# Will this change to a Trainium2 kernel pass its check?

The kernel runs 3 model parts in a row (w2v, aftf, olmo1) on the 8 cores of one Trainium2 chip. It is written with Tile and Bass and kept as a source tree under src/, which a build step joins into one file. The check builds it, runs it in the instruction-level simulator with the race detector on, and compares the outputs with a reference. The source before the change passes.

## The change

~~~diff
--- a/src/aftf/load.py
+++ b/src/aftf/load.py
@@ -27,5 +27,5 @@
     return [blocked(K, "wdn2", "aftf_w_mdown")]
 def late(K):
     t, src = K.A["wo2"], K.ins["aftf_w_o"][:, :].rearrange("(k p) n -> p k n", p=128)
-    return [(t, t[:, :, c : c + 512], src[:, :, c : c + 512]) for c in (0, 512)]
+    return [(t, t[:, k : k + 4, :], src[:, k : k + 4, :]) for k in (0, 4)]
 
--- a/src/aftf/plan.py
+++ b/src/aftf/plan.py
@@ -6,8 +6,8 @@
     "wq2": (22 * KB, (128, 8, 128), BF16, 6, 10),
     "wk2": (24 * KB, (128, 8, 128), BF16, 6, 10),
     "wv2": (20 * KB, (128, 8, 128), BF16, 6, 10),
-    "wup2": (26 * KB, (128, 8, 512), BF16, 3, 14),
-    "wdn2": (34 * KB, (128, 4, 1024), BF16, 6, 14),
+    "wup2": (26 * KB, (128, 8, 512), BF16, 12, 14),
+    "wdn2": (34 * KB, (128, 4, 1024), BF16, 12, 14),
     "wo2": (165 * KB, (128, 8, 1024), BF16, 9, 12),
     "x1_s": (123 * KB + 512, (128, 8, 64), BF16, 8, 10),
     "x1_d": (135 * KB, (128, 8, 512), BF16, 7, 10),
--- a/src/common/project.py
+++ b/src/common/project.py
@@ -39,7 +39,7 @@
     with section(K, "bias_" + p.x) as s:
         s.pool.tick(K.nc.gpsimd.tensor_tensor(out=x[:, :], in0=x[:, :], in1=after[0 : p.T, :], op=ALU.add))
         s.last(s.pool, x, after)
-def columns(K, p):
+def columns(K, p, loads=()):
     nc, a, T = K.nc, K.A, p.T
     z, h, vec = a[p.z], a[p.h], a[p.vec]
     with section(K, "columns_" + p.h) as s:
@@ -48,7 +48,10 @@
             for i, k in enumerate(chunks):
                 x = z[p.at : p.at + T, :].rearrange("p (f k) -> p f k", k=8)[:, :, k]
                 step = nc.tensor.transpose(ps[:, T * i : T * i + T], x, a["ident"][p.at : p.at + T, p.at : p.at + T])
-            clock.wait(s.pe.tick(step))
+            full = s.pe.tick(step)
+            clock.wait(full)
+            if half:
+                K.stream.put(K, s, loads, full)
             for i, k in enumerate(chunks):
                 g, b = vec[:, p.gain + k : p.gain + k + 1], vec[:, p.bias + k : p.bias + k + 1]
                 out, in_ = h[:, k, :], ps[:, T * i : T * i + T]
--- a/src/olmo1/fold.py
+++ b/src/olmo1/fold.py
@@ -1,38 +1,19 @@
 from src.common.section import section
 from src.common.types import ALU
-class Fold:
-    def __init__(self, K, c):
-        self.K, self.c, self.i, self.scaled, self.added = K, c, 0, [], []
-        self.todo = [(w, k) for w in ("up", "gate") for k in range(8)]
-    def into(self, s):
-        self.s = s
-    def step(self):
-        if self.i < len(self.todo):
-            self.scaled.append(self.scale(*self.todo[self.i]))
-        if 0 < self.i <= len(self.todo):
-            self.add(*self.todo[self.i - 1])
-        self.i += 1
-    def scale(self, w, k):
-        s, a, nc = self.s, self.K.A, self.K.nc
-        high, g, t = a[f"{w}{self.c}1"], a["vec3"], a[f"ft{self.c}{self.i % 3}"]
-        s.last(s.dve, high, g, t)
-        s.dve.wait(*self.added[-2:-1])
-        return s.dve.tick(nc.vector.tensor_scalar(out=t[:, :], in0=high[:, k, :], scalar1=g[:, 8 + k : 9 + k], scalar2=None, op0=ALU.mult))
-    def add(self, w, k):
-        s, a, nc = self.s, self.K.A, self.K.nc
-        low, g, t = a[f"{w}{self.c}0"], a["vec3"], a[f"ft{self.c}{(self.i - 1) % 3}"]
-        s.dve.wait(self.scaled[self.i - 1])
-        s.last(s.dve, low, g, t)
-        w_, gain = low[:, k, :], g[:, k : k + 1]
-        step = nc.vector.scalar_tensor_tensor(out=w_, in0=w_, scalar=gain, in1=t[:, :], op0=ALU.mult, op1=ALU.add)
-        self.added.append(s.dve.tick(step))
-def steps(K, fold, n=None):
-    left = len(fold.todo) + 1 - fold.i
-    n = left if n is None else min(n, left)
-    if not n:
-        return
-    with section(K, f"fold{fold.c}{fold.i}") as s:
-        fold.into(s)
-        for _ in range(n):
-            fold.step()
+def run(K, w, half):
+    nc, a, added = K.nc, K.A, []
+    low, high, g = a[f"{w}_l{half}"], a[f"{w}_h{half}"], a["vec3"]
+    def scale(i):
+        k, t = 4 * half + i, a[f"ft{i % 2}"]
+        s.dve.wait(*added[i - 2 : i - 1] if i > 1 else ())
+        return s.dve.tick(nc.vector.tensor_scalar(out=t[:, :], in0=high[:, i, :], scalar1=g[:, 8 + k : 9 + k], scalar2=None, op0=ALU.mult))
+    with section(K, f"fold_{w}{half}") as s:
+        scaled = scale(0)
+        for i in range(4):
+            then = scale(i + 1) if i < 3 else None
+            s.dve.wait(scaled)
+            x, gain = low[:, i, :], g[:, 4 * half + i : 4 * half + i + 1]
+            added.append(s.dve.tick(nc.vector.scalar_tensor_tensor(out=x, in0=x, scalar=gain, in1=a[f"ft{i % 2}"][:, :], op0=ALU.mult, op1=ALU.add)))
+            scaled = then
+        s.last(s.dve, low, high, g, a["ft0"], a["ft1"])
 
--- a/src/olmo1/gateup.py
+++ b/src/olmo1/gateup.py
@@ -9,8 +9,8 @@
             ps, sg = a.pair[j], a[f"sg{j}"]
             for i, w in enumerate(("gate", "up")):
                 for c in range(8):
-                    piece = a[f"{w}{half}0"]
-                    lhsT = piece[:, c, :].rearrange("p (m j) -> p m j", j=4)[:, :, 2 * (q % 2) + j]
+                    piece = a[f"{w}_l{c // 4}"]
+                    lhsT = piece[:, c % 4, 512 * half : 512 * half + 512].rearrange("p (m j) -> p m j", j=4)[:, :, 2 * (q % 2) + j]
                     s.last(s.pe, piece)
                     step = nc.tensor.matmul(ps[:, i, 0:256], lhsT=lhsT, rhs=z[:, :, 32 * c : 32 * c + 32], start=c == 0, stop=c == 7)
                 full = s.pe.tick(step)
--- a/src/olmo1/load.py
+++ b/src/olmo1/load.py
@@ -6,9 +6,10 @@
 def gate_up(K, *names):
     loads = []
     for n in names:
-        c, h, src = int(n[-2]), int(n[-1]), K.ins["olmo1_w_" + n[:-2]]
-        rows = src[1024 * h : 1024 * h + 1024, 512 * c : 512 * c + 512]
-        loads.append((K.A[n], K.A[n][:, :, :], rows.rearrange("(p k) n -> p k n", k=8)))
+        w, h, k = n[:-3], "lh".index(n[-2]), 4 * int(n[-1])
+        rows = K.ins["olmo1_w_" + w][1024 * h : 1024 * h + 1024, :].rearrange("(p k) n -> p k n", k=8)
+        for c in range(k, k + 4, 2):
+            loads.append((K.A[n], K.A[n][:, c - k : c - k + 2, :], rows[:, c : c + 2, :]))
     return loads
 def down(K, *names):
     loads = []
--- a/src/olmo1/plan.py
+++ b/src/olmo1/plan.py
@@ -1,13 +1,11 @@
 from src.common.types import BF16, F32
 KB = 1024
-AT = {"gate00": 0, "gate01": 8, "up00": 46, "up01": 54, "gate10": 16, "gate11": 86, "up10": 8, "up11": 54}
-SPAN = {"gate00": (3, 15), "up00": (3, 15), "gate01": (3, 6), "up01": (3, 6), "gate10": (13, 16), "up10": (8, 16), "gate11": (13, 16), "up11": (8, 16)}
-DOWN = {"dn00": (70, 13), "dn01": (78, 13), "dn10": (165, 16), "dn11": (26, 16)}
+AT = {"gate_l0": (0, 3, 16), "gate_l1": (8, 4, 16), "up_l0": (46, 3, 16), "up_l1": (54, 3, 16), "up_h0": (26, 3, 6), "up_h1": (34, 6, 6), "gate_h0": (86, 13, 15), "gate_h1": (70, 13, 15)}
+DOWN = {"dn00": (70, 16), "dn01": (78, 13), "dn10": (165, 16), "dn11": (26, 16)}
 PLAN = {
-    **{n: (o * KB, (128, 8, 512), BF16, *SPAN[n]) for n, o in AT.items()},
+    **{n: (o * KB, (128, 4, 1024), BF16, since, until) for n, (o, since, until) in AT.items()},
     **{n: (o * KB, (128, 2, 2048), BF16, since, 17) for n, (o, since) in DOWN.items()},
-    **{f"ft0{i}": ((16 + i) * KB, (128, 512), BF16, 6, 12) for i in range(3)},
-    **{f"ft1{i}": ((102 + i) * KB, (128, 512), BF16, 9, 16) for i in range(3)},
+    **{f"ft{i}": ((16 + 2 * i) * KB, (128, 1024), BF16, 6, 15) for i in range(2)},
     "z3_s": (67 * KB, (128, 8, 32), BF16, 15, 16),
     "z3_d": (135 * KB, (128, 8, 256), BF16, 11, 16),
     **{f"hid3_s{q}": ((62 + q) * KB, (128, 2, 256), BF16, 16, 17) for q in range(4)},
--- a/src/schedule.py
+++ b/src/schedule.py
@@ -38,7 +38,7 @@
         rest = qkv.Rest(K, load.project(K) + load.kept(K) + load.up(K) + load.down(K) + load.after(K) + olmo1_load.vectors(K))
         attend.steps(K, both, 12, rest, head=lambda s: w2v_enter.tiles(K, s))
         scatter(K, "mixA_d", "mixA_s")
-        attend.steps(K, both, 3, rest, kept=attend.FLIPS, loads={0: aftf_load.up(K) + olmo1_load.gate_up(K, "up00", "up01")})
+        attend.steps(K, both, 3, rest, kept=attend.FLIPS, loads={0: olmo1_load.gate_up(K, "up_l0", "up_h0", "up_l1", "gate_l0")})
         project.matmuls(K, A)
         project.statistics(K, A)
         aftf_load.columns(K)
@@ -49,8 +49,9 @@
         project.bias(K, A)
         tables.load(K, ACTF.Gelu_apprx_tanh)
         olmo1_load.cast(K)
-        mlp.run(K, A, range(4), range(4), dve=False, loads=olmo1_load.gate_up(K, "gate00", "gate01") + aftf_load.early(K) + aftf_load.positions(K) + aftf_load.after(K))
-        olmo1_fold.steps(K, olmo1_fold.Fold(K, 0))
+        mlp.run(K, A, range(4), range(4), dve=False, loads=olmo1_load.gate_up(K, "up_h1", "gate_l1") + aftf_load.early(K) + aftf_load.positions(K) + aftf_load.after(K))
+        olmo1_fold.run(K, "up", 0)
+        olmo1_fold.run(K, "up", 1)
         scatter(K, "pA_d0", "pA_s0")
         mlp.run(K, A, downs=range(4, 8), dve=False)
         pA = scatter(K, "pA_d1", "pA_s1", later=True)
@@ -72,11 +73,11 @@
         x1()
         gather(K, "hB_d", "hB_s")
         project.bias(K, B)
-        mix.run(K, aftf_load.late(K)[1:])
+        mix.run(K)
         scatter(K, "mix2_d", "mix2_s")
         tables.load(K, ACTF.Gelu_apprx_tanh)
-        mlp.run(K, B, (0, 1))
-        project.matmuls(K, P, aftf_load.down(K) + olmo1_load.gate_up(K, "up11"))
+        mlp.run(K, B, (0, 1), loads=aftf_load.late(K)[1:])
+        project.matmuls(K, P, aftf_load.up(K) + aftf_load.down(K))
         project.statistics(K, P)
         project.norm(K, P)
         mlp.run(K, B, (2,))
@@ -87,12 +88,13 @@
         mlp.run(K, B, (3,), (0, 1), dve=False)
     with exchange.round_of(K, 7, "p2_0_d0", "p2_0_d1", "z3_d", "pB_d0", "pB_d1", "y0_root", "y1_root0"):
         stores.send_stripes(K, a["y0_root"], w2v.A.stripes, a["yA"])
-        mlp.run(K, C, range(4), range(4), loads=olmo1_load.gate_up(K, "gate10"))
+        mlp.run(K, C, range(4), range(4), loads=olmo1_load.gate_up(K, "gate_h0"))
         scatter(K, "p2_0_d0", "p2_0_s0")
         mlp.run(K, C, downs=range(4, 8))
         scatter(K, "p2_0_d1", "p2_0_s1")
-        mlp.run(K, B, downs=(2, 3, 4))
-        finish.run(K, C, ("stg2", 2), olmo1_load.gate_up(K, "up10", "gate11"))
+        olmo1_fold.run(K, "gate", 0)
+        mlp.run(K, B, downs=(2, 3, 4), dve=False)
+        finish.run(K, C, ("stg2", 2), olmo1_load.gate_up(K, "gate_h1"))
         olmo1_enter.run(K, a["y2"])
         mlp.run(K, B, downs=(5, 6))
         olmo1_enter.columns(K)
@@ -100,16 +102,13 @@
         mlp.run(K, B, downs=(7,))
         mlp.run(K, D, range(4))
         tables.load(K, ACTF.Silu)
-        fold = olmo1_fold.Fold(K, 1)
-        olmo1_fold.steps(K, fold, 9)
+        olmo1_fold.run(K, "gate", 1)
         z3()
         scatter(K, "pB_d0", "pB_s0")
         scatter(K, "pB_d1", "pB_s1")
         stores.send_rows(K, a["y1_root0"], a["y2"][0:32, :])
         gateup.quarter(K, 0, olmo1_load.down(K, "dn00", "dn01", "dn10", "dn11"))
-        olmo1_fold.steps(K, fold, 4)
         gateup.quarter(K, 1)
-        olmo1_fold.steps(K, fold)
         finish.run(K, B)
     names = ("p2_1_d0", "p2_1_d1", "p3_d0", "p3_d1", "y0_root", "y1_root1", "y2_root0", "y2_root1")
     with exchange.round_of(K, 8, *names):
~~~

## Review

The change moves tiles in src/olmo1/plan.py, starts wup2 and wdn2 at a later stage in src/aftf/plan.py, rewrites the fold and shifts loads. This look opens the schedule: in which order do the rounds, the loads and the folds stand before the change?

~~~text
$ cat -n src/schedule.py | sed -n '1,80p'
1	from src.aftf import enter, mix, near
2	from src.aftf import groups as aftf_groups
3	from src.aftf import load as aftf_load
4	from src.aftf import plan as aftf_plan
5	from src.common import arena, consts, exchange, finish, mlp, project, stores, tables
6	from src.common.context import Kernel
7	from src.common.types import ACTF
8	from src.olmo1 import down, gateup
9	from src.olmo1 import enter as olmo1_enter
10	from src.olmo1 import fold as olmo1_fold
11	from src.olmo1 import load as olmo1_load
12	from src.olmo1 import plan as olmo1_plan
13	from src.w2v import attend, load, qkv
14	from src.w2v import enter as w2v_enter
15	from src.w2v import config as w2v
16	from src.w2v import plan as w2v_plan
17	from src.w2v.groups import GROUP
18	PLAN = {**consts.PLAN, **w2v_plan.PLAN, **aftf_plan.PLAN, **olmo1_plan.PLAN}
19	def run(tc, ins, outs):
20	    nc = tc.nc
21	    with nc.sbuf_tensor("arena", [128, arena.SIZE // 4], arena.F32) as slab:
22	        K = Kernel(tc, ins, outs, arena.Arena(nc, slab, PLAN))
23	        with tc.manual_schedule():
24	            stages(K)
25	def stages(K):
26	    a, load_ = K.A, K.stream.issue
27	    A, B, (C, D), P = GROUP["A"], GROUP["B"], aftf_groups.STRIPES, aftf_groups.PROJECT
28	    load_(K, "first", load.first(K))
29	    load.entered(K)
30	    consts.make(K)
31	    qkv.zeros(K)
32	    load_(K, "late_rows", load.late_rows(K) + aftf_load.rows(K))
33	    K.read_rank()
34	    with exchange.round_of(K, 5, "h0_1", "mixA_d", "hA_d", "pA_d0", "pA_d1"):
35	        w2v_enter.rows_first(K)
36	        gather(K, "h0_1", "h0_s")
37	        both = attend.Attend(K, (w2v.A, w2v.B))
38	        rest = qkv.Rest(K, load.project(K) + load.kept(K) + load.up(K) + load.down(K) + load.after(K) + olmo1_load.vectors(K))
39	        attend.steps(K, both, 12, rest, head=lambda s: w2v_enter.tiles(K, s))
40	        scatter(K, "mixA_d", "mixA_s")
41	        attend.steps(K, both, 3, rest, kept=attend.FLIPS, loads={0: aftf_load.up(K) + olmo1_load.gate_up(K, "up00", "up01")})
42	        project.matmuls(K, A)
43	        project.statistics(K, A)
44	        aftf_load.columns(K)
45	        project.norm(K, A)
46	        project.columns(K, A)
47	        gather(K, "hA_d", "hA_s")
48	        attend.steps(K, both, 5, rest)
49	        project.bias(K, A)
50	        tables.load(K, ACTF.Gelu_apprx_tanh)
51	        olmo1_load.cast(K)
52	        mlp.run(K, A, range(4), range(4), dve=False, loads=olmo1_load.gate_up(K, "gate00", "gate01") + aftf_load.early(K) + aftf_load.positions(K) + aftf_load.after(K))
53	        olmo1_fold.steps(K, olmo1_fold.Fold(K, 0))
54	        scatter(K, "pA_d0", "pA_s0")
55	        mlp.run(K, A, downs=range(4, 8), dve=False)
56	        pA = scatter(K, "pA_d1", "pA_s1", later=True)
57	        attend.steps(K, both, 6, rest)
58	        pA()
59	    with exchange.round_of(K, 6, "mixB_d", "x1_d", "hB_d", "mix2_d", "h2_d0", "h2_d1"):
60	        scatter(K, "mixB_d", "mixB_s")
61	        finish.run(K, A, ("stg2", 0), aftf_load.late(K)[:1])
62	        enter.run(K, a["yA"])
63	        project.columns(K, aftf_groups.ENTER)
64	        x1 = gather(K, "x1_d", "x1_s", later=True)
65	        enter.residual(K, a["yA"])
66	        project.matmuls(K, B)
67	        near.weigh(K)
68	        project.statistics(K, B)
69	        near.flip(K)
70	        project.norm(K, B)
71	        project.columns(K, B)
72	        x1()
73	        gather(K, "hB_d", "hB_s")
74	        project.bias(K, B)
75	        mix.run(K, aftf_load.late(K)[1:])
76	        scatter(K, "mix2_d", "mix2_s")
77	        tables.load(K, ACTF.Gelu_apprx_tanh)
78	        mlp.run(K, B, (0, 1))
79	        project.matmuls(K, P, aftf_load.down(K) + olmo1_load.gate_up(K, "up11"))
80	        project.statistics(K, P)
~~~

Lines 25 to 80 gave the order of the first round and most of the second; the arena is in src/common/arena.py. This look reads it: what do the last two numbers of a plan entry mean, and does it check overlap?

~~~text
$ cat -n src/common/arena.py | sed -n '1,29p'
1	from src.common.types import BF16, F32
2	SIZE = 207 * 1024
3	PAIRS = 4
4	ROOT = {"y0_root": [1280, 1024], "y1_root0": [256, 1024], "y1_root1": [256, 1024], "y2_root0": [256, 1536], "y2_root1": [256, 512]}
5	def width(shape, dtype):
6	    n = 4 if dtype == F32 else 2
7	    for d in shape[1:]:
8	        n *= d
9	    return n
10	def check(plan):
11	    rows = [(o, o + width(s, t), a, b, n) for n, (o, s, t, a, b) in plan.items()]
12	    for i, (lo, hi, a, b, n) in enumerate(rows):
13	        assert hi <= SIZE and lo % 32 == 0, f"{n} ends at {hi}"
14	        for lo2, hi2, a2, b2, n2 in rows[:i]:
15	            assert hi <= lo2 or hi2 <= lo or b < a2 or b2 < a, f"{n} and {n2} share bytes in stages {max(a, a2)}..{min(b, b2)}"
16	class Arena:
17	    def __init__(self, nc, slab, plan):
18	        check(plan)
19	        base = nc.lookup_mloc(slab).addr
20	        self.t = {n: nc.alloc_sbuf_tensor_at(n, list(s), t, offset=base + o) for n, (o, s, t, _, _) in plan.items()}
21	        for name, shape in ROOT.items():
22	            self.t[name] = nc.dram_tensor(name, shape, BF16)
23	        self.pair = [nc.alloc_psum_tensor(f"pair{i}", [128, 2, 512], F32) for i in range(PAIRS)]
24	    def __getitem__(self, name):
25	        return self.t[name]
26	    def bank(self, i):
27	        return self.pair[i // 2][:, i % 2, :]
28	    def half(self, i):
29	        return self.pair[i // 2][:, i % 2, :].bitcast(BF16)
~~~

This look reads the load stream: when is a load issued, and which accesses does it wait for?

~~~text
$ cat -n src/common/stream.py | sed -n '1,26p'
1	from src.common.section import section, whole
2	RING = 8
3	class Stream:
4	    def __init__(self, tc):
5	        self.ring = [tc.alloc_semaphore(f"load{i}") for i in range(RING)]
6	        self.turn = 0
7	    def put(self, K, s, loads, *marks):
8	        s.sp.wait(*marks)
9	        for tensor, dst, src, *slow in loads:
10	            sem = self.ring[self.turn % RING]
11	            n = s.loads.get(sem.num, 0)
12	            if self.turn >= RING:
13	                K.nc.sync.wait_ge(sem, n)
14	            s.loads[sem.num] = n + 16
15	            K.nc.sync.dma_start(out=dst, in_=src, allow_slow_non_contiguous=bool(slow)).then_inc(sem, 16)
16	            s.done.setdefault((sem, n + 16), []).append(whole(tensor))
17	            self.turn += 1
18	    def issue(self, K, name, loads):
19	        with section(K, "load_" + name) as s:
20	            self.put(K, s, loads)
21	def folded(K, name, src, k=8):
22	    t = K.A[name]
23	    return t, whole(t), K.ins[src][:, :].rearrange("(p k) n -> p k n", k=k)
24	def blocked(K, name, src):
25	    t = K.A[name]
26	    return t, whole(t), K.ins[src][:, :].rearrange("(k p) n -> p k n", p=128)
~~~

This look reads the section code: what do last, wait, tick and the end of a section do?

~~~text
$ cat -n src/common/section.py | sed -n '1,40p'
1	from contextlib import contextmanager
2	ENGINES = ("tensor", "scalar", "vector", "gpsimd")
3	def whole(t):
4	    return t[tuple(slice(None) for _ in t.shape)]
5	class Clock:
6	    def __init__(self, section, engine, sem):
7	        self.section, self.engine, self.sem, self.n, self.seen = section, engine, sem, 0, {}
8	    def tick(self, step):
9	        step.then_inc(self.sem, 1)
10	        self.n += 1
11	        return self, self.n
12	    def wait(self, *marks):
13	        for clock, n in marks:
14	            if clock.section is self.section and self.seen.get(clock, 0) < n:
15	                self.seen[clock] = n
16	                self.engine.wait_ge(clock.sem, n)
17	class Section:
18	    def __init__(self, nc, sems, done):
19	        self.done, self.at_end, self.loads = done, {}, {}
20	        self.sp = Clock(self, nc.sync, None)
21	        self.clocks = [Clock(self, getattr(nc, e), sem) for e, sem in zip(ENGINES, sems)]
22	        self.pe, self.act, self.dve, self.pool = self.clocks
23	    def free(self, mark, *tensors):
24	        self.done.setdefault((mark[0].sem, mark[1]), []).extend(map(whole, tensors))
25	    def last(self, clock, *tensors):
26	        for t in tensors:
27	            self.at_end[clock, t.name] = t
28	    def close(self):
29	        for (clock, _), t in self.at_end.items():
30	            self.free((clock, clock.n), t)
31	        for c in self.clocks:
32	            if c.n:
33	                self.done.setdefault((c.sem, c.n), [])
34	@contextmanager
35	def section(K, name):
36	    done = {}
37	    with K.nc.named_scope(name), K.tc.tile_critical(name=name, done=done):
38	        s = Section(K.nc, K.sems, done)
39	        yield s
40	        s.close()
~~~

This look reads the middle plan: which tiles of src/aftf/plan.py share bytes with the moved ones?

~~~text
$ cat -n src/aftf/plan.py | sed -n '1,37p'
1	from src.common.types import BF16, F32
2	KB = 1024
3	PLAN = {
4	    "pos": (42 * KB, (128, 4, 512), BF16, 6, 9),
5	    "nearT": (156 * KB + 256, (128, 1280), BF16, 8, 10),
6	    "wq2": (22 * KB, (128, 8, 128), BF16, 6, 10),
7	    "wk2": (24 * KB, (128, 8, 128), BF16, 6, 10),
8	    "wv2": (20 * KB, (128, 8, 128), BF16, 6, 10),
9	    "wup2": (26 * KB, (128, 8, 512), BF16, 3, 14),
10	    "wdn2": (34 * KB, (128, 4, 1024), BF16, 6, 14),
11	    "wo2": (165 * KB, (128, 8, 1024), BF16, 9, 12),
12	    "x1_s": (123 * KB + 512, (128, 8, 64), BF16, 8, 10),
13	    "x1_d": (135 * KB, (128, 8, 512), BF16, 7, 10),
14	    "heT": (62 * KB, (128, 512), BF16, 10, 10),
15	    "hvT": (63 * KB, (128, 512), BF16, 10, 10),
16	    "sig": (64 * KB, (128, 512), BF16, 10, 10),
17	    "heN": (65 * KB, (128, 4, 128), BF16, 10, 10),
18	    "hvN": (66 * KB, (128, 4, 128), BF16, 10, 10),
19	    "rden": (114 * KB, (128, 512), F32, 10, 10),
20	    "mix2_s": (119 * KB, (128, 8, 64), BF16, 10, 12),
21	    "mix2_d": (120 * KB, (128, 8, 64), BF16, 10, 12),
22	    "xC": (110 * KB, (64, 1024), F32, 8, 15),
23	    "zg2": (205 * KB, (64, 1024), BF16, 8, 15),
24	    **{f"h2_s{h}": (124 * KB + 512 + 512 * h, (128, 8, 32), BF16, 12, 14) for h in range(2)},
25	    **{f"h2_d{h}": ((127 + 4 * h) * KB, (128, 8, 256), BF16, 10, 14) for h in range(2)},
26	    **{f"hid2_{h}": ((155 + 2 * h) * KB, (128, 4, 256), BF16, 14, 14) for h in range(2)},
27	    **{f"p2_{h}_s{j}": ((165 + 8 * h + 2 * j) * KB, (128, 8, 128), BF16, 14, 15) for h in range(2) for j in range(2)},
28	    **{f"p2_{h}_d{j}": ((169 + 8 * h + 2 * j) * KB, (128, 8, 128), BF16, 13, 15) for h in range(2) for j in range(2)},
29	    "y2": (42 * KB, (64, 1024), BF16, 15, 17),
30	    "bo2": (199 * KB, (64, 1024), BF16, 5, 8),
31	    "bd2": (201 * KB, (64, 1024), BF16, 5, 15),
32	    "vec2": (197 * KB + 160, (128, 40), F32, 0, 15),
33	    "rows2": (34 * KB, (1, 4992), BF16, 0, 5),
34	    "stg2": (197 * KB + 512, (128, 3, 16), F32, 4, 15),
35	    "negmax": (198 * KB + 512, (128, 8), F32, 0, 10),
36	    "bkrow": (198 * KB + 128, (1, 128), BF16, 0, 10),
37	}
~~~

This look reads the first plan: which tiles of src/w2v/plan.py share bytes with the moved ones?

~~~text
$ cat -n src/w2v/plan.py | sed -n '1,57p'
1	from src.common.types import BF16, F32
2	KB = 1024
3	PLAN = {
4	    **{f"xt{t}": ((46 + 2 * t) * KB, (128, 1024), BF16, 0, 0) for t in range(5)},
5	    "xe1": (56 * KB, (80, 1024), BF16, 0, 0),
6	    "sq": (147 * KB + 512, (128, 4, 1024), BF16, 0, 0),
7	    "h0_s": (58 * KB, (128, 8, 80), BF16, 0, 1),
8	    "h0_0": (0, (128, 8, 640), BF16, 0, 2),
9	    "h0_1": (10 * KB, (128, 8, 640), BF16, 0, 2),
10	    "wq1": (121 * KB, (128, 8, 128), BF16, 0, 2),
11	    "wk1": (123 * KB, (128, 8, 128), BF16, 0, 2),
12	    "wv1": (125 * KB, (128, 8, 128), BF16, 0, 2),
13	    "vT": (190 * KB, (128, 640), BF16, 1, 2),
14	    "qA": (135 * KB, (128, 512), BF16, 0, 6),
15	    "qB": (136 * KB, (128, 768), BF16, 0, 6),
16	    "kT0": (137 * KB + 512, (128, 1280), BF16, 0, 6),
17	    "kT1": (156 * KB + 256, (128, 1280), BF16, 0, 7),
18	    "v": (140 * KB, (128, 10, 128), BF16, 0, 6),
19	    "p0": (142 * KB + 512, (128, 640), BF16, 2, 6),
20	    "p1": (142 * KB + 1792, (128, 640), BF16, 2, 6),
21	    "p2": (142 * KB + 3072, (128, 640), BF16, 2, 6),
22	    "p3": (142 * KB + 4352, (128, 640), BF16, 2, 6),
23	    **{f"pT{i}": ((181 * KB, 147 * KB + 512)[i // 2] + 4480 * (i % 2), (128, 5, 448), BF16, 2, 6) for i in range(4)},
24	    "wo1": (70 * KB, (128, 8, 1024), BF16, 0, 7),
25	    "wup1": (86 * KB, (128, 8, 512), BF16, 0, 9),
26	    "wdn1": (94 * KB, (128, 4, 1024), BF16, 0, 11),
27	    "xA": (102 * KB, (64, 1024), F32, 0, 8),
28	    "xB": (106 * KB, (96, 1024), F32, 0, 13),
29	    "xAb": (110 * KB, (64, 1024), BF16, 0, 5),
30	    "xBb": (195 * KB, (96, 1024), BF16, 0, 9),
31	    "mixA_s": (114 * KB, (128, 8, 64), BF16, 2, 4),
32	    "mixA_d": (115 * KB, (128, 8, 64), BF16, 0, 4),
33	    "mixB_s": (116 * KB, (128, 8, 96), BF16, 3, 7),
34	    "mixB_d": (117 * KB + 512, (128, 8, 96), BF16, 0, 7),
35	    "hA_s": (121 * KB, (128, 8, 64), BF16, 4, 6),
36	    "hB_s": (122 * KB, (128, 8, 96), BF16, 7, 9),
37	    "hA_d": (127 * KB, (128, 8, 512), BF16, 0, 6),
38	    "hB_d": (143 * KB, (128, 8, 768), BF16, 7, 9),
39	    "hidA": (159 * KB, (128, 4, 512), BF16, 6, 6),
40	    "hidB": (159 * KB, (128, 4, 768), BF16, 9, 11),
41	    **{f"pA_s{h}": (165 * KB + 4096 * h, (128, 8, 256), BF16, 6, 8) for h in range(2)},
42	    **{f"pA_d{h}": (173 * KB + 4096 * h, (128, 8, 256), BF16, 0, 8) for h in range(2)},
43	    **{f"pB_s{h}": (181 * KB + 6144 * h, (128, 8, 384), BF16, 11, 13) for h in range(2)},
44	    **{f"pB_d{h}": (143 * KB + 6144 * h, (128, 8, 384), BF16, 11, 13) for h in range(2)},
45	    "yA": (193 * KB, (64, 1024), BF16, 8, 10),
46	    "yB": (195 * KB, (96, 1024), BF16, 13, 14),
47	    "rows0": (22 * KB, (1, 2304), BF16, 0, 0),
48	    "rows1": (27 * KB, (1, 2688), BF16, 0, 1),
49	    "vec0": (198 * KB + 576, (128, 18), F32, 0, 2),
50	    "vec1": (197 * KB, (128, 40), F32, 0, 13),
51	    "bo1": (66 * KB, (1, 1024), BF16, 0, 7),
52	    "bd1": (68 * KB, (96, 1024), BF16, 0, 13),
53	    "st1": (62 * KB + 512, (128, 6, 16), F32, 0, 1),
54	    "stg1": (197 * KB + 768, (128, 2, 16), F32, 4, 13),
55	    "att1": (63 * KB, (128, 22, 4), F32, 2, 6),
56	    "zg": (64 * KB, (96, 1024), BF16, 4, 7),
57	}
~~~

Arena.check works by stage, and Stream.put waits for its marks and for the ring semaphore. This look reads the finish code: does the first half of wo2 and the load of gate_h1 wait for the reads of the partial sums?

~~~text
$ cat -n src/common/finish.py | sed -n '1,31p'
1	from src.common.section import section
2	from src.common.types import ALU
3	def run(K, p, stats=None, loads=()):
4	    nc, a, T, ident = K.nc, K.A, p.T, K.A["ident"]
5	    x, y, rows = a[p.x], a[p.y], slice(p.at, p.at + T)
6	    parts = [a[f"{p.pd}{h}"] for h in range(2)]
7	    with section(K, f"finish_{p.y}{p.at}") as s:
8	        summed = []
9	        for h, (e, copy) in enumerate(((s.dve, nc.vector.tensor_copy), (s.act, nc.scalar.copy))):
10	            ps = a.bank(h)[:, 0 : 4 * T]
11	            for r in range(8):
12	                mm = nc.tensor.matmul(ps, lhsT=ident[:, :], rhs=parts[h][:, r, :], start=r == 0, stop=r == 7)
13	            full = s.pe.tick(mm)
14	            e.wait(full)
15	            summed.append(e.tick(copy(parts[h][:, 0, :], ps)))
16	            s.last(e, parts[h], a.pair[0])
17	        for h in range(2):
18	            ps, cols = a.half(2 + h)[rows, 0:512], slice(512 * h, 512 * h + 512)
19	            s.pe.wait(summed[h])
20	            for j in range(4):
21	                mm = nc.tensor.transpose(ps[:, 128 * j : 128 * j + 128], parts[h][:, 0, T * j : T * j + T], ident[:, :])
22	            full = s.pe.tick(mm)
23	            K.stream.put(K, s, loads if h else (), full)
24	            s.dve.wait(full)
25	            done = s.dve.tick(nc.vector.tensor_tensor(out=y[rows, cols], in0=x[rows, cols], in1=ps, op=ALU.add))
26	            if stats:
27	                s.dve.wait(done)
28	                s.dve.tick(nc.vector.bn_stats(out=a[stats[0]][rows, stats[1], 2 + 6 * h : 8 + 6 * h], in_=y[rows, cols]))
29	                s.last(s.dve, a[stats[0]])
30	        s.last(s.pe, *parts, ident)
31	        s.last(s.dve, x, y, a.pair[1])
~~~

This look reads the attention steps: after which mark do the loads of item 0 stand?

~~~text
$ cat -n src/w2v/attend.py | sed -n '55,126p'
55	        if self.ends(i - 4):
56	            self.mixed.append(mix(K, s, *self.todo[i - 4][:2], self.copied[-2:], self.mixed[-1:]))
57	        self.i += 1
58	def weigh(K, s, unit, i, pair_free, p_free):
59	    nc, a = K.nc, K.A
60	    g, b, e, q0, _ = unit
61	    q, pair, p, att = a["q" + g.name], a.pair[i % 2], a[f"p{i % 4}"], a["att1"]
62	    st = att[:, i, :]
63	    s.pe.wait(*pair_free)
64	    for half in range(2):
65	        c = BLOCK * b + 320 * half
66	        for e1 in (0, 1) if e is None else (e,):
67	            rows, kT = slice(64 * e1, 64 * e1 + 64), a[f"kT{e1}"]
68	            out, cols = (pair[rows, half, 0:320], slice(q0, q0 + 64)) if e is None else (pair[:, half, 0:320], slice(q0, q0 + 128))
69	            step = nc.tensor.matmul(out, lhsT=q[:, cols], rhs=kT[:, c : c + 320], start=True, stop=True)
70	    s.dve.wait(s.pe.tick(step))
71	    top = s.dve.tick(nc.vector.tensor_reduce(out=st[:, 0:1], in_=pair[:, :, 0:320], axis=AX.XY, op=ALU.max, negate=True))
72	    s.act.wait(top, *p_free)
73	    out = p[:, :].rearrange("p (h c) -> p h c", h=2)
74	    s.last(s.pe, q, a["kT0"], a["kT1"])
75	    s.last(s.act, pair, att, p)
76	    return s.act.tick(nc.scalar.activation(out=out, in_=pair[:, :, 0:320], func=ACTF.Exp, bias=st[:, 0:1], scale=1.0, accum_out=st[:, 1:2]))
77	def scale(K, s, i, ready):
78	    nc, p, att = K.nc, K.A[f"p{i % 4}"], K.A["att1"]
79	    st = att[:, i, :]
80	    s.dve.wait(ready)
81	    s.dve.wait(s.dve.tick(nc.vector.reciprocal(st[:, 2:3], st[:, 1:2])))
82	    s.last(s.dve, p, att)
83	    return s.dve.tick(nc.vector.tensor_scalar(out=p[:, :], in0=p[:, :], scalar1=st[:, 2:3], scalar2=None, op0=ALU.mult))
84	def flip(K, s, i, bank, ready, bank_free):
85	    nc, p, ps = K.nc, K.A[f"p{i % 4}"], K.A.half(bank)
86	    s.pe.wait(ready, *bank_free)
87	    for r in range(5):
88	        step = nc.tensor.transpose(ps[:, 128 * r : 128 * r + 128], p[:, 128 * r : 128 * r + 128], K.A["ident"][:, :])
89	    s.last(s.pe, p, K.A["ident"], K.A.pair[bank // 2])
90	    return s.pe.tick(step), bank
91	def copy(K, s, unit, i, ready, bank):
92	    nc, a = K.nc, K.A
93	    _, b, e, _, c = unit
94	    cols = a.half(bank)[:, 0:640].rearrange("p (r t) -> p r t", r=5)
95	    clock, put = (s.dve, nc.vector.tensor_copy) if i % 4 == 3 else (s.act, nc.scalar.copy)
96	    clock.wait(ready)
97	    for e1 in (0, 1) if e is None else (e,):
98	        pT, n = a[f"pT{2 * b + e1}"], 64 if e is None else 128
99	        step = put(pT[:, :, c : c + n], cols[:, :, 64 * e1 : 64 * e1 + 64] if e is None else cols)
100	        s.last(clock, pT, a.pair[bank // 2])
101	    return clock.tick(step)
102	def mix(K, s, g, b, ready, bank_free):
103	    nc, a, n = K.nc, K.A, g.spans[b][1]
104	    out, mixed = a.bank(5)[:, 0:n], a[f"mix{g.name}_s"]
105	    s.pe.wait(*ready, *bank_free)
106	    for r in range(5):
107	        for e in range(2):
108	            rows, pT = slice(64 * e, 64 * e + 64), a[f"pT{2 * b + e}"]
109	            step = nc.tensor.matmul(out[rows, :], lhsT=a["v"][:, 5 * b + r, rows], rhs=pT[:, r, 0:n], start=r == 0, stop=r == 4)
110	            s.last(s.pe, pT, a["v"])
111	    s.dve.wait(s.pe.tick(step))
112	    for c, h, s0, ns in pieces(g, b):
113	        dst, src = mixed[:, s0 : s0 + ns, 32 * h : 32 * h + 32], out[:, c : c + 32 * ns].rearrange("p (s i) -> p s i", i=32)
114	        step = nc.vector.tensor_scalar(out=dst, in0=src, scalar1=a["vec1"][:, BV : BV + 1], scalar2=None, op0=ALU.add)
115	    s.last(s.dve, mixed, a["vec1"], a.pair[2])
116	    return s.dve.tick(step)
117	def steps(K, attend, n, rest=None, kept=FLIPS[:1], head=None, loads={}):
118	    with section(K, f"attend{attend.i}") as s:
119	        if head:
120	            head(s)
121	        attend.into(s)
122	        for i in range(n):
123	            attend.step(rest)
124	            if i in loads:
125	                K.stream.put(K, s, loads[i], (s.pe, s.pe.n))
126	    assert len(attend.copied) == len(attend.flipped) or attend.flipped[-1][1] in kept, "the transposes of a paused unit would be lost"
~~~

attend.py lines 117 to 125 put the loads after the PE mark of step 0. This look reads the Rest class: which of its steps can still read h0_0 or other tiles at 0 to 34 KB when gate_l0 and up_h0 are loaded?

~~~text
$ cat -n src/w2v/qkv.py | sed -n '50,115p'
50	        n = self.CHUNKS.get(i, (0, 0))[place] if place < 2 else 0
51	        for _ in range(n):
52	            next(self.pieces)
53	        if not place and i in self.NEEDS:
54	            s.pe.wait(*self.marks)
55	        if place == 2 and i in self.WARM:
56	            bank = 7 if i > 5 else 5
57	            s.pe.wait(*self.free[bank])
58	            warm.matmuls(K, K.A.bank(bank), self.WARM[i])
59	            s.last(s.pe, K.A["ident"], K.A.pair[bank // 2])
60	    def project(self, bank, cols, w, tokens, by, block=1):
61	        ps = self.K.A.bank(bank)[:, cols]
62	        self.s.pe.wait(*self.free[bank])
63	        for k in range(8):
64	            step = self.K.nc.tensor.matmul(ps, lhsT=self.K.A[w][:, k, :], rhs=tokens(k), start=k == 0, stop=k == 7)
65	            if k < 7 and k % by == by - 1:
66	                yield
67	        self.full = self.s.pe.tick(step)
68	        self.s.last(self.s.pe, self.K.A[w], self.K.A[f"h0_{block}"])
69	    def ready(self, bank, mark):
70	        self.free[bank] = [mark]
71	        self.s.last(mark[0], self.K.A.pair[bank // 2])
72	        self.marks.append(mark)
73	    def all(self):
74	        K, h0, h1 = self.K, self.h0, self.h1
75	        first, rest = (lambda k: h1[:, :, 80 * k : 80 * k + 64]), (lambda k: h1[:, :, 80 * k + 64 : 80 * k + 80])
76	        five, seven = K.A.bank(5), K.A.bank(7)
77	        yield from self.project(7, slice(0, 512), "wk1", first, 2)
78	        K.stream.put(K, self.s, self.loads, self.full)
79	        self.ready(7, keys(K, self.s, self.s.act, BLOCK, 512, seven, self.full))
80	        yield
81	        yield from self.project(5, slice(0, 128), "wk1", rest, 8)
82	        yield
83	        yield from self.project(5, slice(128, 320), "wq1", lambda k: self.some(k, 1), 8)
84	        keys(K, self.s, self.s.dve, BLOCK + 512, 128, five[:, 0:128], self.full)
85	        self.ready(5, queries(K, self.s, "A", 320, 192, five[:, 128:320], self.full))
86	        yield
87	        yield from self.project(7, slice(0, 512), "wv1", first, 2)
88	        self.transposed(7, seven, 0, 512)
89	        yield
90	        yield from self.project(5, slice(0, 128), "wv1", rest, 8)
91	        self.transposed(5, five[:, 0:128], 512, 128)
92	        yield
93	        s, vT, ps = self.s, K.A["vT"], K.A.half(7)[:, 0:640]
94	        s.pe.wait(*self.free[5], *self.free[7])
95	        for t in range(5):
96	            step = K.nc.tensor.transpose(ps[:, 128 * t : 128 * t + 128], vT[:, 128 * t : 128 * t + 128], K.A["ident"][:, :])
97	        s.last(s.pe, vT, K.A["ident"])
98	        s.last(s.act, vT)
99	        self.ready(7, valued(K, s, s.act, 5, 5, ps, s.pe.tick(step)))
100	        yield
101	        yield from self.project(7, slice(0, 320), "wq1", lambda k: parity(h0[:, k, :], 0), 3, block=0)
102	        self.ready(7, queries(K, self.s, "B", 0, 320, seven[:, 0:320], self.full))
103	        yield
104	        yield from self.project(7, slice(0, 192), "wq1", lambda k: self.some(k, 0), 8)
105	        yield
106	        yield from self.project(7, slice(192, 320), "wq1", lambda k: h1[:, 6:8, 80 * k : 80 * k + 64], 8)
107	        yield
108	        yield from self.project(7, slice(320, 448), "wq1", rest, 8)
109	        self.ready(7, queries(K, self.s, "B", 320, 448, seven[:, 0:448], self.full))
110	        yield
111	    def some(self, k, odd):
112	        return self.h1[:, 0:6, 80 * k : 80 * k + 64].rearrange("p r (i two) -> p r i two", two=2)[:, :, :, odd]
113	    def transposed(self, bank, ps, c, n):
114	        self.s.act.wait(self.full)
115	        self.ready(bank, self.s.act.tick(self.K.nc.scalar.copy(self.K.A["vT"][:, c : c + n], ps)))
~~~

Rest.all in qkv.py reads h0_0 and h0_1 as pieces. This look reads the start of the file: at which attention steps are the last pieces drawn, before or after step 12?

~~~text
$ cat -n src/w2v/qkv.py | sed -n '22,52p'
22	        if clock is s.act:
23	            step = nc.scalar.activation(out=out, in_=ps[rows, :], func=ACTF.Identity, bias=bias)
24	        else:
25	            step = nc.vector.tensor_scalar(out=out, in0=ps[rows, :], scalar1=bias, scalar2=None, op0=ALU.add)
26	        s.last(clock, kT, K.A["vec0"])
27	    return clock.tick(step)
28	def queries(K, s, g, c, n, ps, full):
29	    q, b = K.A["q" + g], K.A["vec0"][:, BQ : BQ + 1]
30	    s.dve.wait(full)
31	    s.last(s.dve, q, K.A["vec0"])
32	    return s.dve.tick(K.nc.vector.tensor_scalar(out=q[:, c : c + n], in0=ps, scalar1=b, scalar2=0.125, op0=ALU.add, op1=ALU.mult))
33	def valued(K, s, clock, t, n, ps, full):
34	    clock.wait(full)
35	    s.last(clock, K.A["v"])
36	    copy = K.nc.scalar.copy if clock is s.act else K.nc.vector.tensor_copy
37	    return clock.tick(copy(K.A["v"][:, t : t + n, :], ps.rearrange("p (t f) -> p t f", f=128)))
38	def parity(cols, odd):
39	    return cols.rearrange("p (i two) -> p i two", two=2)[:, :, odd]
40	class Rest:
41	    CHUNKS = {2: (2, 1), 3: (2, 1), 4: (2, 1), 5: (2, 1), 8: (1, 1), 9: (1, 0), 12: (0, 1), 13: (0, 1), 14: (0, 1)}
42	    WARM = {0: 3, 1: 7, 6: 2, 7: 2, 20: 3, 21: 3, 22: 3, 23: 2}
43	    NEEDS = (5, 10, 11, 15)
44	    def __init__(self, K, loads):
45	        self.K, self.h0, self.h1, self.marks, self.loads = K, K.A["h0_0"], K.A["h0_1"], [], loads
46	        self.free = {5: [], 7: []}
47	        self.pieces = self.all()
48	    def go(self, s, i, place):
49	        K, self.s = self.K, s
50	        n = self.CHUNKS.get(i, (0, 0))[place] if place < 2 else 0
51	        for _ in range(n):
52	            next(self.pieces)
~~~

This look searches the docs for the rules of the done argument: which page says how waits on marks work?

~~~text
$ grep -rnE 'done=|done\b.*(mark|semaphore|critical)' docs
(library or docs, not printed)
~~~

Counting the yields of Rest.all gives 15 pieces through h0_0 and 18 in all; CHUNKS draws 12 by step 5, 15 by step 9, so h0_0 is done before step 12 and steps 12 to 14 read h0_1 at 10 KB and above. The search pointed to 02-tile.md lines 118 to 160. What are the rules of done?

~~~text
$ cat -n docs/trainium-docs/programming-models/02-tile.md | sed -n '116,172p'
(library or docs, not printed)
~~~

For sections with done=, 02-tile.md says that Tile raises the values of the wait_ge calls in the body by what a listed semaphore had already counted when the section began, that tensors placed by alloc_sbuf_tensor_at on shared bytes under different names have their accesses ordered in ordinary code and at the borders of a section, and that a tile listed under more than one key counts as finished once each of those values has been reached. Rest.go and the 02-tile.md rules are read; the core-to-core sends are not. How does the changed kernel come out?

## Verdict

1. The change splits gate and up by rows k instead of columns, moves tiles, folds everything before quarter 0, and delays the loads of wup2 and half of wo2; wdn2 stays in project.matmuls of P, now behind wup2.
2. Shared bytes: up_h0 at 26 KB ends at stage 6, wup2 starts at 12; up_h1 and wdn2 at 34 KB likewise, rows2 ends at 5. gate_h1 (13..15) meets dn00 (16) at 70 KB; ft0 and ft1 fill 16 to 20 KB, below wv2. Arena.check holds on these numbers.
3. Real readers: gate_l0 goes to 0 to 8 KB, its load issued behind the PE mark of step 12; h0_0 is last read by piece 15, drawn at step 9. Pieces 16 to 18 read h0_1 from 10 KB; gate_l1 comes later, in mlp A.
4. Order: with done=, Tile orders accesses to tensors placed by alloc_sbuf_tensor_at on shared bytes under different names at the borders of a section, and a tile listed under more than one key counts as finished once each of those values has been reached. finish.py puts wo2 after the PE mark behind both sums and transposes.
5. Fold: scale(i+1) waits for added[i-1] before reusing ft; each add waits for its scale, or a later DVE count. Indices 4*half+i match vec3; gateup reads piece c//4, row c%4, columns 512*half.
6. Counts: ring reuse waits before incrementing; section counts accumulate. The new SP wait in columns targets a PE tick already issued, as in finish.py line 23.
7. Weighs most: the early gate_l0 load, closed by step 3. Likely still open: completion of sends whose sources lie under new tiles (h0_s under up_l1, as up01 before).

Forecast: passes.

## The check

~~~text
tile_stack_w2v_aftf_olmo1.py: 39 modules, 1448 lines
Relative error of output 0 in the simulator: 3.680e-03
Relative error of output 1 in the simulator: 4.888e-03
Relative error of output 2 in the simulator: 5.939e-03
1 passed
~~~

## What the pass rests on

The run passed with 1 passed and three small relative errors. The new fold writes ft0 and reads it back on DVE, with a wait between them. This look searches the docs: may a DVE instruction overlap the next on the same engine, so that a read without a wait is a race?

~~~text
$ grep -rnE 'same engine|same-engine|RaceCondition|race detector' docs
(library or docs, not printed)
~~~

Yes, with limits: the search pointed to 02-vector-engine.md lines 325 to 354, where some DVE reads of what the instruction straight before wrote were stale on trn2 in the default ordering mode with no semaphore between, but some instructions are held. Which pairs are held, and would the add after two scales be one of them?

~~~text
$ cat -n docs/trainium-docs/engines/02-vector-engine.md | sed -n '322,358p'
(library or docs, not printed)
~~~

In the model of 02-vector-engine.md a DVE instruction is held over a difference in start quadrants; ft0, low, high and vec3 all start at partition 0, so in that model no add is held behind the scales of its section. What does the check report when the wait between a scale and the add that reads its product is taken away?

s.dve.wait(scaled) in src/olmo1/fold.py makes adds 0 and 3 of a section start after the DVE scale that wrote their ft tile; for adds 1 and 2 the count is already seen. The rewritten fold folds every row of gate and up through the two ft tiles, and Tile adds no wait between the instructions of a section's body. Without it, add 0 of each fold section reads ft0 with no wait behind scale 0, and add 3 reads ft1 with none behind scale 3. The waits for added cover adds 1 and 2. The race detector should likely report scale 0 and add 0.

~~~diff
--- a/src/olmo1/fold.py
+++ b/src/olmo1/fold.py
@@ -11,7 +11,6 @@
         scaled = scale(0)
         for i in range(4):
             then = scale(i + 1) if i < 3 else None
-            s.dve.wait(scaled)
             x, gain = low[:, i, :], g[:, 4 * half + i : 4 * half + i + 1]
             added.append(s.dve.tick(nc.vector.scalar_tensor_tensor(out=x, in0=x, scalar=gain, in1=a[f"ft{i % 2}"][:, :], op0=ALU.mult, op1=ALU.add)))
             scaled = then
~~~

Data race: the race detector should stop the run with a RaceCondition on ft0 between two DVE instructions of src/olmo1/fold.py, the tensor_scalar that writes it and the scalar_tensor_tensor that reads it, likely in section fold_up0.

~~~text
tile_stack_w2v_aftf_olmo1.py: 39 modules, 1447 lines
E   concourse.bass_interp.WorkerRaceCondition: Worker process crashed during simulation: 1 (exit code 1), 2 (exit code 1), 3 (exit code 1), 4 (exit code 1), 5 (exit code 1), 6 (exit code 1), 7 (exit code 1), 8 (exit code 1)
E   Worker 1 raised bass_rust.RaceCondition: Single-core race (core 0)
E   READ(timed_kernel/ft0_217) without proper synchronization with prior op WRITE(timed_kernel/ft0_217) which is DVE instruction #127, but this READ is only synchronized with DVE instructions through #126.
E   Prior Instruction I-1453 : DVE TensorScalarPtr wait:S[Pool_88]>=8 out=[dt.bfloat16@timed_kernel/ft0_217_set:[[1024, 128], [1, 1024]]] in=[dt.bfloat16@timed_kernel/up_h0_209_set:[[4096, 128], [1, 1024]], dt.float32@timed_kernel/vec3_236_set+8:[[16, 128], [1, 1]]] op0=AluOpType.mult reverse0=False op1=AluOpType.bypass reverse1=False apply_transpose=False is_tensor_scalar_addr=False is_scalar_tensor_tensor=False is_tensor_tensor_scan=False negate_second_output=False  update:S[steps_vector]++1 layer=timed_kernel/fold_up0
E   Current Instruction I-1455 : DVE TensorScalarPtr wait:S[load3]>=80 out=[dt.bfloat16@timed_kernel/up_l0_207_set:[[4096, 128], [1, 1024]]] in=[dt.bfloat16@timed_kernel/up_l0_207_set:[[4096, 128], [1, 1024]], dt.float32@timed_kernel/vec3_236_set:[[16, 128], [1, 1]], dt.bfloat16@timed_kernel/ft0_217_set:[[1024, 128], [1, 1024]]] op0=AluOpType.mult reverse0=False op1=AluOpType.add reverse1=False apply_transpose=False is_tensor_scalar_addr=False is_scalar_tensor_tensor=True is_tensor_tensor_scan=False negate_second_output=False  update:S[steps_vector]++1 layer=timed_kernel/fold_up0
E   Prior WRITE AP: PhysicalAccessPattern(ap=[[1024, 128], [1, 1024]], offset=0, dtype=dt.bfloat16, dynamic_ap_info=None, memref='timed_kernel/ft0_217', memsetref='timed_kernel/ft0_217_set', shape_register=None, bass_ap=None)
E   Current READ AP: PhysicalAccessPattern(ap=[[1024, 128], [1, 1024]], offset=0, dtype=dt.bfloat16, dynamic_ap_info=None, memref='timed_kernel/ft0_217', memsetref='timed_kernel/ft0_217_set', shape_register=None, bass_ap=None)
E   Shadow view of prior WRITE:905
E   Shadow view of current READ:905
E   Prior Instruction Traceback:
E     File "test_sim_stack_w2v_aftf_olmo1.py", line 1161, in test_tile_stack_w2v_aftf_olmo1
E       _rtest()
E     File "test_sim_stack_w2v_aftf_olmo1.py", line 867, in test_tile_stack_w2v_aftf_olmo1
E       _ret = tile_stack_w2v_aftf_olmo1_kernel(tc, ins, outs)
E     File "src/main.py:6, in tile_stack_w2v_aftf_olmo1_kernel
E       schedule__run(tc, ins, outs)
E     File "src/schedule.py:24, in schedule__run
E       schedule__stages(K)
E     File "src/schedule.py:53, in schedule__stages
E       olmo1_fold__run(K, "up", 0)
E     File "src/olmo1/fold.py:11, in olmo1_fold__run
E       scaled = scale(0)
E     File "src/olmo1/fold.py:9, in scale
E       return s.dve.tick(nc.vector.tensor_scalar(out=t[:, :], in0=high[:, i, :], scalar1=g[:, 8 + k : 9 + k], scalar2=None, op0=common_types__ALU.mult))
E   Current Instruction Traceback:
E     File "test_sim_stack_w2v_aftf_olmo1.py", line 1161, in test_tile_stack_w2v_aftf_olmo1
E       _rtest()
E     File "test_sim_stack_w2v_aftf_olmo1.py", line 867, in test_tile_stack_w2v_aftf_olmo1
E       _ret = tile_stack_w2v_aftf_olmo1_kernel(tc, ins, outs)
E     File "src/main.py:6, in tile_stack_w2v_aftf_olmo1_kernel
E       schedule__run(tc, ins, outs)
E     File "src/schedule.py:24, in schedule__run
E       schedule__stages(K)
E     File "src/schedule.py:53, in schedule__stages
E       olmo1_fold__run(K, "up", 0)
E     File "src/olmo1/fold.py:15, in olmo1_fold__run
E       added.append(s.dve.tick(nc.vector.scalar_tensor_tensor(out=x, in0=x, scalar=gain, in1=a[f"ft{i % 2}"][:, :], op0=common_types__ALU.mult, op1=common_types__ALU.add)))
E   caused by RuntimeError: in instruction I-1455: OpDebugInfo(OpDebugInfoData { op_name: None, tensorizer_id: None, filename: Some("tile_stack_w2v_aftf_olmo1.py"), lineno: Some(789), bass_funcname: Some("olmo1_fold__run"), kernel_name: Some("test_tile_stack_w2v_aftf_olmo1:timed_kernel/fold_up0"), 
E   (The other workers' errors are in this exception's `raised`, and on stderr.)
1 failed
~~~

## Why

The changed kernel passed. In src/olmo1/fold.py each tensor_scalar writes ft0 or ft1 on DVE, and a later scalar_tensor_tensor on DVE reads that tile. s.dve.wait(scaled) issues a wait for adds 0 and 3 of a section; the waits on added already cover adds 1 and 2. With the line removed, the run failed: RaceCondition on ft0 in fold_up0, the write being DVE instruction #127 and the read synchronized only through #126. The run stopped there, so add 3 was not tested. The runs do not isolate the tile addresses, the moved loads or the SP wait in columns. To carry away: in these folds, adds that read a tile scaled earlier in their section held where DVE had waited at least up to that scale's count, and add 0 of fold_up0 raced without such a wait.

Read before the verdict: src/schedule.py:1-80, src/common/arena.py:1-29, src/common/stream.py:1-26, src/common/section.py:1-40, src/aftf/plan.py:1-37, src/w2v/plan.py:1-57, src/common/finish.py:1-31, src/w2v/attend.py:55-126, src/w2v/qkv.py:50-115, src/w2v/qkv.py:22-52, docs/trainium-docs/programming-models/02-tile.md:116-172.
